# Will this change to a Trainium2 kernel pass its check?

The kernel runs 3 model parts in a row (opt, t5dec, granited) on the 8 cores of one Trainium2 chip. It is written with Tile and Bass and kept as a source tree under src/, which a build step joins into one file. The check builds it, runs it in the instruction-level simulator with the race detector on, and compares the outputs with a reference. The source before the change passes.

## The change

~~~diff
--- a/src/common/vectors.py
+++ b/src/common/vectors.py
@@ -1,10 +1,10 @@
 from src.common.consts import boot, const
 from src.common.kit import BF16, F32, G, J, P
 class ByFeature:
-    def __init__(self, kit, vectors):
-        self.kit, self.count = kit, {name: v.shape[0] for name, v in vectors.items()}
+    def __init__(self, kit, name, vectors, ring):
+        self.kit, self.name, self.count = kit, name, {name: v.shape[0] for name, v in vectors.items()}
         self.rows = J * sum(self.count.values())
-        self.raw = kit.arena.tile("row", [self.rows, 4 * P], BF16, 1)
+        self.raw = kit.arena.place(f"raw_{name}", kit.arena.plan[ring][0], [self.rows, 4 * P], BF16)
         at = 0
         for name, v in vectors.items():
             n = J * self.count[name]
@@ -16,7 +16,7 @@
         cols = self.raw[:].rearrange("n (p g) -> n g p", g=G)
         for g in range(G):
             kit.nc.tensor.transpose(ps[:, g * rows : (g + 1) * rows], cols[:, g, :], kit.ident[:rows, :rows])
-        out = const(kit, "v_features", [P, rows // J, J * G], F32)
+        out = const(kit, f"v_{self.name}", [P, rows // J, J * G], F32)
         kit.nc.vector.tensor_copy(out=out[:].rearrange("p n (j g) -> p (n j) g", g=G), in_=ps[:, : G * rows].rearrange("p (g n) -> p n g", g=G))
         at, parts = 0, {}
         for name, n in self.count.items():
--- a/src/opt/chain.py
+++ b/src/opt/chain.py
@@ -8,18 +8,21 @@
 from src.opt.config import CHUNKS, EPS, LAYERS, SCALE
 class Opt:
     def __init__(self, kit):
-        self.kit, self.xs, self.v, self.done, self.result = kit, None, None, Counter(), {}
+        self.kit, self.xs, self.v, self.done, self.result = kit, None, {}, Counter(), {}
         self.stage = Counter()
         self.hids = Permits(2)
     def own_tokens(self):
-        yield from self.kit.stream.need("optxown")
+        yield from self.kit.stream.need("optown")
         yield lambda: self.done[0, "projected"] > 0
         self.xs = intake.own_tokens(self.kit)
     def take_vectors(self, v):
-        kit, self.v = self.kit, v
+        kit = self.kit
+        self.v |= v
+        if "b_q" not in v:
+            return
         b = const(kit, "o_bq8", [P, LAYERS, 2], F32)
         kit.nc.vector.tensor_scalar(out=b[:], in0=v["b_q"], scalar1=SCALE, scalar2=None, op0=ALU.mult)
-        v["b_q"] = b
+        self.v["b_q"] = b
     def passed(self, l, *names):
         for n in names:
             self.done[l, n] += 1
@@ -45,7 +48,7 @@
             if l:
                 h = yield from self.normed(c, l, "g_a", "b_a")
             else:
-                h = yield from intake.normed(kit, c, lambda: self.v and (self.v["g_a"][:, 0, :], self.v["b_a"][:, 0, :]))
+                h = yield from intake.normed(kit, c, lambda: (self.v["g_a"][:, 0, :], self.v["b_a"][:, 0, :]))
             yield lambda: l == 0 or done[l - 1, "attended"] == CHUNKS
             if c == 0:
                 self.cache = attention.Cache(kit)
--- a/src/opt/intake.py
+++ b/src/opt/intake.py
@@ -5,10 +5,10 @@
 from src.common.weave import Soon
 from src.opt.config import CHUNKS, EPS
 OWN = CHUNKS * CHUNK.n
-STAGED = [("row", 0), ("t_ck", 0), ("t_cv", 0)]
+STAGED = ("t_ck", "t_cv", "row")
+WARM = 36
 def rows(kit, c):
-    ring, k = STAGED[c]
-    tile = kit.arena.place(f"x_rows{c}", kit.arena.plan[ring][k], [P, D], BF16)
+    tile = kit.arena.place(f"x_rows{c}", kit.arena.plan[STAGED[c]][0], [P, D], BF16)
     src = kit.ins["opt_x"][c * P : (c + 1) * P, :]
     kit.stream.fill(tile, [(tile[:, a : a + D // 2], src[:, a : a + D // 2]) for a in (0, D // 2)])
     return tile
@@ -16,14 +16,10 @@
     raw = kit.arena.place("x_raw", kit.arena.plan["o_hid"][0], [OWN, D], BF16)
     x, pid = kit.ins["opt_x"], kit.nc.sync.partition_id()
     spans = [(0, FIRST, 0), (FIRST, CHUNK.n - FIRST, CORES * FIRST)] + [(c * CHUNK.n, CHUNK.n, c * P) for c in (1, 2)]
-    for at, own, first in spans:
-        kit.nc.sync.dma_start(out=raw[at : at + own, :], in_=x[bass.ds(pid * own + first, own), :])
+    kit.stream.fill(raw, [(raw[at : at + own, :], x[bass.ds(pid * own + first, own), :]) for at, own, first in spans])
     return raw
-def plan(kit, *names):
-    for n in names:
-        kit.stream.plan(f"optx{n}", 0, lambda n=n: own_rows(kit) if n == "own" else rows(kit, n))
 def own_tokens(kit):
-    raw, ps, out = kit.stream.get("optxown"), kit.arena.turn(), []
+    raw, ps, out = kit.stream.get("optown"), kit.arena.turn(), []
     for k, cols in enumerate(by_feature(raw[:])):
         kit.flip(ps[:, k * OWN : (k + 1) * OWN], cols)
     turned = ps[:, : 16 * OWN].rearrange("p (k c i) -> p c k i", c=CHUNKS, i=CHUNK.n)
@@ -32,13 +28,18 @@
         kit.nc.vector.tensor_copy(out=CHUNK.grid(x[:]), in_=turned[:, c])
         out.append(x)
     return out
+def warm(kit):
+    acc = kit.arena.acc()
+    for n in range(WARM):
+        kit.nc.tensor.matmul(acc[:, :P], lhsT=kit.ident[:], rhs=kit.ident[:], start=True, stop=True)
 def normed(kit, c, gain_bias):
     nc, out = kit.nc, kit.boxes.full(c)
     yield from kit.stream.need(f"optx{c}")
     x = kit.stream.get(f"optx{c}")
     norm.rows(kit, x[:], EPS)
     yield Soon(5.5)
-    yield lambda: gain_bias() is not None
+    if not c:
+        warm(kit)
     gain, bias = gain_bias()
     order, cols, slots = kit.ident if c else kit.order_0, by_feature(x[:]), CHUNK.slots(out)
     for first in range(0, len(cols), 4):
--- a/src/opt/weights.py
+++ b/src/opt/weights.py
@@ -1,17 +1,18 @@
 from src.common import vectors
 from src.common.kit import G, J, P
-def features(kit):
-    return {n: kit.ins["opt_" + n] for n in ("g_a", "b_a", "b_o", "g_m", "b_m", "b_down")}
+FIRST_VECTORS = ("g_a", "b_a")
+def features(kit, first):
+    return {n: kit.ins["opt_" + n] for n in (FIRST_VECTORS if first else ("b_o", "g_m", "b_m", "b_down"))}
 def biases(kit):
-    i = kit.ins
-    rows = [i["opt_" + n].rearrange("l (a p) -> (l a) p", p=P) for n in ("b_q", "b_k", "b_v")]
-    parts = [vectors.interleaved(kit, "b_up", i["opt_b_up"]), vectors.transposed(kit, "b_qkv", rows)]
-    yield [next(p) for p in parts]
-    up, cols = [next(p) for p in parts]
-    v = {"b_up": up}
-    for n, name in enumerate(("b_q", "b_k", "b_v")):
-        v[name] = cols[:, 4 * n : 4 * n + 4].rearrange("p (l a) -> p l a", a=2)
-    yield v
+    rows = [kit.ins["opt_" + n].rearrange("l (a p) -> (l a) p", p=P) for n in ("b_q", "b_k", "b_v")]
+    part = vectors.transposed(kit, "b_qkv", rows)
+    yield next(part)
+    cols = next(part)
+    yield {n: cols[:, 4 * a : 4 * a + 4].rearrange("p (l a) -> p l a", a=2) for a, n in enumerate(("b_q", "b_k", "b_v"))}
+def hidden_biases(kit):
+    part = vectors.interleaved(kit, "b_up", kit.ins["opt_b_up"])
+    yield next(part)
+    yield {"b_up": next(part)}
 def by_feature(w):
     return w.rearrange("(j p g) n -> p j (g n)", j=J, g=G)
 def square(kit, w):
--- a/src/schedule.py
+++ b/src/schedule.py
@@ -37,7 +37,7 @@
     def __init__(self, kit):
         self.kit = kit
         consts.identity(kit)
-        self.features = ByFeature(kit, opt_weights.features(kit) | t5_weights.features(kit))
+        self.features = ByFeature(kit, "first", opt_weights.features(kit, True), "x_out")
         self.biases = opt_weights.biases(kit)
         next(self.biases)
         consts.make(kit)
@@ -46,11 +46,13 @@
         self.loads()
     def loads(self):
         kit = self.kit
-        intake.plan(kit, 0)
+        rows = [lambda c=c: kit.stream.plan(f"optx{c}", 0, lambda: intake.rows(kit, c)) for c in range(3)]
+        rows[0]()
         opt_weights.plan_attention(kit, 0, "vk")
-        intake.plan(kit, "own", 1)
+        rows[1]()
         opt_weights.plan_attention(kit, 0, "q")
-        intake.plan(kit, 2)
+        kit.stream.plan("optown", 0, lambda: intake.own_rows(kit))
+        rows[2]()
         opt_weights.plan_attention(kit, 0, "o")
         opt_weights.plan_up(kit, 0)
         kit.stream.plan("slower", 0, kit.stream.slower)
@@ -73,13 +75,19 @@
         for c in (1, 2):
             w.add(lambda c=c: CHUNKS + self.opt.stage[c], self.opt.chain(c))
         w.add(LATE, self.turn_vectors())
-        w.add(LATE, self.opt.own_tokens())
+        w.add(CHUNKS - 1, self.opt.own_tokens())
         w.add(LATE, self.outputs())
         w.run()
     def turn_vectors(self):
-        self.vectors = self.features.turn()
-        yield
-        self.opt.take_vectors(self.vectors | next(self.biases))
+        kit = self.kit
+        yield 1.9
+        self.opt.take_vectors(self.features.turn() | next(self.biases))
+        features = ByFeature(kit, "features", opt_weights.features(kit, False) | t5_weights.features(kit), "x_out")
+        biases = opt_weights.hidden_biases(kit)
+        next(biases)
+        yield 12.0
+        self.vectors = features.turn()
+        self.opt.take_vectors(self.vectors | next(biases))
     def prepare(self):
         kit = self.kit
         yield lambda: self.opt.done[0, "projected"] == 3
~~~

## Review

The diff moves the raw vector rows into the place of x_out and rewrites the weave in src/schedule.py. This look reads that file from the top: in what order do the vectors, the row loads, the chains and the outputs start, and who holds x_out?

~~~text
$ cat -n src/schedule.py | sed -n '1,80p'
1	from contextlib import ExitStack
2	from concourse import mybir
3	from src.common import collect, consts
4	from src.common.arena import Arena
5	from src.common.exchange import Exchange
6	from src.common.groups import CHUNK, FIRST
7	from src.common.kit import CORES, TABLES, P, Kit
8	from src.common.mailbox import Mailboxes
9	from src.common.pipeline import Pipeline
10	from src.common.stream import Stream
11	from src.common.vectors import ByFeature
12	from src.common.weave import Permits, Weaver
13	from src.granited import weights as granite_weights
14	from src.granited.layer import Granite
15	from src.layout import plan
16	from src.opt import intake
17	from src.opt import weights as opt_weights
18	from src.opt.chain import Opt
19	from src.t5dec import weights as t5_weights
20	from src.t5dec.layer import Layer as T5
21	SENDS = 60
22	E = mybir.EngineType
23	BY_HAND = {E.PE, E.Activation, E.DVE, E.Pool}
24	LOADS, CRITICAL, CHUNKS, SOURCE, KEYS, LATE = 0, 1, 10, 15, 16, 20
25	def run(tc, ins, outs):
26	    kit = Kit(tc, ins, outs)
27	    with ExitStack() as stack:
28	        kit.arena = Arena(kit, stack, plan())
29	        kit.boxes = Mailboxes(kit)
30	        kit.exchange = Exchange(kit, stack, kit.boxes.all, SENDS)
31	        kit.weaver, kit.stream, kit.pipeline = Weaver(kit), Stream(kit), Pipeline(kit)
32	        kit.rows, kit.scores = Permits(len(kit.arena.plan["row"])), Permits(2)
33	        stack.enter_context(tc.manual_schedule(engines=BY_HAND))
34	        kit.nc.scalar.preload_act_table_set(TABLES)
35	        Program(kit).run()
36	class Program:
37	    def __init__(self, kit):
38	        self.kit = kit
39	        consts.identity(kit)
40	        self.features = ByFeature(kit, opt_weights.features(kit) | t5_weights.features(kit))
41	        self.biases = opt_weights.biases(kit)
42	        next(self.biases)
43	        consts.make(kit)
44	        consts.masks(kit)
45	        self.opt = Opt(kit)
46	        self.loads()
47	    def loads(self):
48	        kit = self.kit
49	        intake.plan(kit, 0)
50	        opt_weights.plan_attention(kit, 0, "vk")
51	        intake.plan(kit, "own", 1)
52	        opt_weights.plan_attention(kit, 0, "q")
53	        intake.plan(kit, 2)
54	        opt_weights.plan_attention(kit, 0, "o")
55	        opt_weights.plan_up(kit, 0)
56	        kit.stream.plan("slower", 0, kit.stream.slower)
57	        t5_weights.plan_source_weights(kit)
58	        t5_weights.plan_source(kit, 0)
59	        opt_weights.plan_down(kit, 0)
60	        opt_weights.plan_attention(kit, 1, "vkqo")
61	        t5_weights.plan_source(kit, 1)
62	        opt_weights.plan_up(kit, 1)
63	        opt_weights.plan_down(kit, 1)
64	        for q in (2, 3):
65	            t5_weights.plan_source(kit, q)
66	        t5_weights.plan_layer(kit)
67	        granite_weights.plan(kit)
68	    def run(self):
69	        kit, w = self.kit, self.kit.weaver
70	        w.add(LOADS, kit.stream.loader())
71	        w.add(CRITICAL, self.critical())
72	        w.add(SOURCE, self.prepare())
73	        for c in (1, 2):
74	            w.add(lambda c=c: CHUNKS + self.opt.stage[c], self.opt.chain(c))
75	        w.add(LATE, self.turn_vectors())
76	        w.add(LATE, self.opt.own_tokens())
77	        w.add(LATE, self.outputs())
78	        w.run()
79	    def turn_vectors(self):
80	        self.vectors = self.features.turn()
~~~

The printed lines show line 32 counts kit.rows from the plan's row ring, and lines 47-77 show the order of loads and tasks; they did not show who holds x_out. Line 15 imports plan from src/layout.py. At what offsets do x_out, row, t_ck, t_cv and o_hid lie there?

~~~text
$ cat -n src/layout.py | sed -n '1,80p'
1	from src.common.consts import CONSTS
2	from src.common.mailbox import BOXES
3	from src.common.stream import SLOT
4	from src.granited.plan import RINGS as GRANITED
5	from src.opt import plan as opt
6	from src.t5dec import plan as t5
7	LIMIT = 212_700
8	KB = 1024
9	SHARED = [
10	    ("row", 4 * KB, 2),
11	    ("x_out", KB // 2, 4),
12	    ("n_sq", KB, 2),
13	    ("n_t", KB, 2),
14	    ("n_stat", 128, 8),
15	    ("n_part", 128, 4),
16	    ("a_stat", 32, 16),
17	]
18	def stack(plan, base, rings):
19	    for name, size, slots in rings:
20	        assert name not in plan and size % 32 == 0, name
21	        plan[name] = [base + k * size for k in range(slots)]
22	        base += size * slots
23	    return base
24	def slots(base, end):
25	    return [base + 2 * SLOT * k for k in range((end - base) // (2 * SLOT))]
26	def plan():
27	    out = {}
28	    boxes = stack(out, 0, CONSTS)
29	    source = stack(out, boxes, BOXES)
30	    shared = stack(out, source, t5.EARLY)
31	    early = stack(out, shared, SHARED)
32	    later = stack(out, early, opt.RINGS)
33	    assert stack(out, out["a_prob"][0], t5.SCORED) <= later
34	    stack(out, later, [("boot", KB // 2, 9)])
35	    tail = stack(out, later, t5.RINGS)
36	    end = stack(out, tail, opt.TAIL)
37	    assert stack(out, tail, GRANITED) <= end
38	    out["w"] = slots(-(-end // 32) * 32, LIMIT)
39	    out["w_attention"] = slots(source, shared) + slots(early, later)
40	    out["w_rest"] = slots(out["w_attention"][-1] + 2 * SLOT, tail)
41	    return out
~~~

src/layout.py lines 10-11 give x_out four slots of 512 bytes right after two row slots of 4 KB. A raw tile of 512 BF16 columns takes 1 KB, so it spans x_out slots 0 and 1. Lines 1-41 did not show t_ck, t_cv or o_hid. Which lines use x_out, row, v_features, t_ck, o_hid or CONSTS?

~~~text
$ grep -rnE 'x_out|"row"|v_features|"t_c[kv]"|"o_hid"|CONSTS|kit\.rows|def place|def const|def boot|boot\(|b_qkv|def acc|def turn|\.vectors\b' src
src/schedule.py:11:from src.common.vectors import ByFeature
src/schedule.py:32:        kit.rows, kit.scores = Permits(len(kit.arena.plan["row"])), Permits(2)
src/schedule.py:79:    def turn_vectors(self):
src/schedule.py:80:        self.vectors = self.features.turn()
src/schedule.py:82:        self.opt.take_vectors(self.vectors | next(self.biases))
src/schedule.py:86:        self.t5 = T5(kit, self.vectors)
src/schedule.py:92:        granite = Granite(self.kit, self.vectors["granite"][:, 0, :])
src/common/arena.py:14:    def place(self, name, offset, shape, dtype):
src/common/arena.py:24:    def acc(self):
src/common/arena.py:28:    def turn(self):
src/common/mailbox.py:3:BOXES = [("box_rows", 4096, 3), ("box_full", 4096, 3), ("box_hidden", 2048, 1), ("box_out", 4096, 2)]
src/common/mailbox.py:10:        self.out_tiles = [tile("box_out", 2048) for _ in range(2)]
src/common/project.py:2:def accumulate(kit, out, terms, start=True, stop=True):
src/common/consts.py:4:CONSTS = [("const", 32, 280)]
src/common/consts.py:5:def const(kit, name, shape, dtype):
src/common/consts.py:13:def boot(kit, width=P, dtype=F32, rows=P):
src/common/consts.py:17:    ones = kit.ones = boot(kit)
src/common/consts.py:33:    wide = boot(kit, grp.n)
src/common/consts.py:49:    zeros, plain = boot(kit), boot(kit)
src/common/consts.py:54:    token, mixed, own = boot(kit), boot(kit), boot(kit, 1)
src/common/vectors.py:7:        self.raw = kit.arena.tile("row", [self.rows, 4 * P], BF16, 1)
src/common/vectors.py:13:    def turn(self):
src/common/vectors.py:19:        out = const(kit, "v_features", [P, rows // J, J * G], F32)
src/common/vectors.py:29:    raw = boot(kit, n * m, BF16)
src/common/vectors.py:38:    raw = boot(kit, P, BF16)
src/common/collect.py:3:    x16 = kit.arena.tile("x_out", [P, grp.width], BF16, k)
src/common/collect.py:8:    yield kit.rows.free
src/common/collect.py:9:    slot = kit.rows.take()
src/common/collect.py:10:    rows = arena.tile("row", [grp.n, 2048], BF16, slot)
src/common/collect.py:25:    kit.rows.give(slot)
src/common/softmax.py:19:def turned(kit, prob, out, rows):
src/common/residual.py:8:    yield kit.rows.free
src/common/residual.py:9:    k = kit.rows.take()
src/common/residual.py:10:    y = arena.tile("row", [grp.total, 2048], BF16, k)
src/common/residual.py:18:    kit.rows.give(k)
src/t5dec/plan.py:2:    ("t_ck", 4096, 1),
src/t5dec/plan.py:3:    ("t_cv", 4096, 1),
src/t5dec/memory.py:7:        self.k = kit.arena.tile("t_ck", [P, 2, CORES * P], BF16)
src/t5dec/memory.py:8:        self.v = kit.arena.tile("t_cv", [P, CORES, COLS], BF16)
src/t5dec/memory.py:9:    def turn(self, tokens, out):
(64 lines in all)
~~~

The result cut at 40 lines but showed x_out at src/common/collect.py line 3 and the row permits in collect.py and residual.py; neither is touched by a permit for raw or x_rows. How does src/common/arena.py place a tile over bytes that another tile holds?

~~~text
$ cat -n src/common/arena.py | sed -n '1,45p'
1	from concourse import bass
2	from src.common.kit import BF16, F32, P
3	BANK = 2048
4	ACC, SCORE, TURN = (0, 1, 2), (3, 5), (7,)
5	class Arena:
6	    def __init__(self, kit, stack, plan):
7	        tc = kit.tc
8	        self.sbuf = stack.enter_context(tc.tile_pool(name="arena", bufs=1))
9	        self.psum = stack.enter_context(tc.tile_pool(name="banks", bufs=1, space=bass.MemoryType.PSUM))
10	        self.plan, self.count = plan, {}
11	    def next(self, ring, slots):
12	        n = self.count[ring] = self.count.get(ring, -1) + 1
13	        return n % slots
14	    def place(self, name, offset, shape, dtype):
15	        return self.sbuf.tile(list(shape), dtype, name=name, tag=name, offset=offset)
16	    def tile(self, ring, shape, dtype, k=None):
17	        offsets = self.plan[ring]
18	        if k is None:
19	            k = self.next(ring, len(offsets))
20	        return self.place(f"{ring}{k}", offsets[k], shape, dtype)
21	    def banks(self, kind, banks, shape, dtype, k=None):
22	        k = banks[self.next(kind, len(banks)) if k is None else k]
23	        return self.psum.tile(list(shape), dtype, name=f"{kind}{k}", tag=f"{kind}{k}", offset=k * BANK)
24	    def acc(self):
25	        return self.banks("acc", ACC, [P, 512], F32)
26	    def score(self, k):
27	        return self.banks("sc", SCORE, [P, 2, 512], F32, k)
28	    def turn(self):
29	        return self.banks("tp", TURN, [P, 1024], BF16)
~~~

The list showed that src/common/collect.py line 3 places x_out with index k, and that lines 8-25 take a row slot under kit.rows. When is the x_out tile written and sent, and which slot does k name?

~~~text
$ cat -n src/common/collect.py | sed -n '1,40p'
1	from src.common.kit import BF16, G, J, P
2	def rounded(kit, grp, x, k):
3	    x16 = kit.arena.tile("x_out", [P, grp.width], BF16, k)
4	    kit.nc.vector.tensor_copy(out=x16[:], in_=x[:])
5	    return x16
6	def send(kit, grp, x16, spans, when=None, after=None):
7	    arena = kit.arena
8	    yield kit.rows.free
9	    slot = kit.rows.take()
10	    rows = arena.tile("row", [grp.n, 2048], BF16, slot)
11	    dst = rows[:].rearrange("i (j p g) -> i j g p", j=J, g=G)
12	    own = grp.grid(x16[:])
13	    for half in range(2):
14	        ps = arena.turn()
15	        for a in range(8):
16	            kit.flip(ps[: grp.n, a * P : (a + 1) * P], own[:, 8 * half + a, :])
17	        for a in range(2):
18	            kit.evac(dst[:, 2 * half + a], ps[: grp.n, a * 512 : (a + 1) * 512].rearrange("i (g p) -> i g p", g=G))
19	        yield 3.0
20	    if when:
21	        yield when
22	    for first, n, out, box in spans:
23	        kit.exchange.gather(box, rows[first : first + n, :], "R i f -> S (R i) f", after and after())
24	        kit.stream.store(out, box)
25	    kit.rows.give(slot)
~~~

The list showed src/common/residual.py lines 8-18 taking and giving a row slot. The changed STAGED puts x_rows2 into row slot 0 of the plan. What in these lines keeps a residual tile off those bytes while x_rows2 is unread?

~~~text
$ cat -n src/common/residual.py | sed -n '1,40p'
1	from src.common.exchange import ROWS
2	from src.common.kit import ALU, BF16, F32, P, by_feature
3	from src.common.weave import Soon
4	SCATTER = 11.0
5	GATHER = 14.0
6	def send_sums(kit, grp, m, w, reads, c=0):
7	    arena = kit.arena
8	    yield kit.rows.free
9	    k = kit.rows.take()
10	    y = arena.tile("row", [grp.total, 2048], BF16, k)
11	    for n in range(4):
12	        cols = slice(n * 512, (n + 1) * 512)
13	        kit.pipeline.bank([(a, b[:, cols]) for a, b in zip(m, w)], y[:, cols], y, reads)
14	        if n < 3:
15	            yield Soon(0.0)
16	    rows = kit.boxes.rows(c)
17	    kit.exchange.scatter(rows, y[:], ROWS)
18	    kit.rows.give(k)
19	    yield Soon(SCATTER)
20	    return rows
21	def share(kit, grp, h, c=0):
22	    full = kit.boxes.full(c)
23	    kit.exchange.gather(full, h[:])
24	    yield GATHER
25	    return full
26	def fold(kit, grp, rows, x, new):
27	    ps = kit.arena.acc()
28	    for a, cols in enumerate(by_feature(rows)):
29	        kit.mm(ps[:, a * grp.n : (a + 1) * grp.n], cols, kit.pick[:])
30	    kit.nc.vector.tensor_tensor(out=new[:], in0=ps[:, : grp.width], in1=x[:], op=ALU.add)
31	    return new
32	def own(kit, grp, k):
33	    return kit.arena.tile(f"x_own_{grp.name}", [P, grp.width], F32, k)
34	def add_bias(kit, grp, x, bias, out):
35	    kit.nc.vector.tensor_tensor(out=grp.grid(out[:]), in0=grp.grid(x[:]), in1=grp.over_i(bias), op=ALU.add)
36	    return out
~~~

Lines 6-18 of residual.py guard row slots by kit.rows, with no mention of x_rows; which slot is taken first stays open. Line 34 of src/layout.py puts boot at later, where t5.RINGS also starts. Hazards named: x_rows2 over a residual row; raw over x_out; constants over capacity; optown over o_hid. How does consts.py hand out boot slots?

~~~text
$ cat -n src/common/consts.py | sed -n '1,75p'
1	from src.common.groups import CHUNK, FIRST
2	from src.common.kit import ALU, BF16, CORES, D, F32, P, X
3	MASKED = -1.0e30
4	CONSTS = [("const", 32, 280)]
5	def const(kit, name, shape, dtype):
6	    arena = kit.arena
7	    units = arena.plan["const"]
8	    need = -(-shape[-1] * (shape[1] if len(shape) == 3 else 1) * (4 if dtype == F32 else 2) // 32)
9	    at = arena.count.get("const", 0)
10	    assert at + need <= len(units), name
11	    arena.count["const"] = at + need
12	    return arena.place(name, units[at], shape, dtype)
13	def boot(kit, width=P, dtype=F32, rows=P):
14	    return kit.arena.tile("boot", [rows, width], dtype)
15	def identity(kit):
16	    nc = kit.nc
17	    ones = kit.ones = boot(kit)
18	    nc.vector.memset(ones[:], 1.0)
19	    kit.ident32 = const(kit, "c_ident", [P, P], F32)
20	    nc.gpsimd.affine_select(out=kit.ident32[:], in_=ones[:], pattern=[[-1, P]], base=0, channel_multiplier=1, compare_op=ALU.is_equal, fill=0.0)
21	    kit.ident = const(kit, "c_ident16", [P, P], BF16)
22	    nc.vector.tensor_copy(out=kit.ident[:], in_=kit.ident32[:])
23	def make(kit):
24	    nc, ones = kit.nc, kit.ones
25	    kit.mean = const(kit, "c_mean", [P, P], F32)
26	    nc.vector.tensor_scalar(out=kit.mean[:], in0=ones[:], scalar1=1.0 / D, scalar2=None, op0=ALU.mult)
27	    kit.eps = {}
28	    for e in (1e-5, 1e-6):
29	        kit.eps[e] = const(kit, f"c_eps{e}", [P, 1], F32)
30	        nc.vector.memset(kit.eps[e][:], e)
31	    kit.pick = pick(kit, CHUNK)
32	def pick(kit, grp):
33	    wide = boot(kit, grp.n)
34	    kit.nc.vector.tensor_reduce(out=wide[:], in_=kit.ident32[:].rearrange("p (r i) -> p i r", r=CORES), axis=X, op=ALU.add)
35	    out = const(kit, "c_pick", [P, grp.n], BF16)
36	    kit.nc.vector.tensor_copy(out=out[:], in_=wide[:])
37	    return out
38	def halves(kit, src, name):
39	    out = []
40	    for first in (0, 64):
41	        t = const(kit, f"{name}{first}", [P, P], BF16)
42	        for half in (0, 64):
43	            eng = kit.nc.vector if first == half else kit.nc.gpsimd
44	            eng.tensor_copy(out=t[half : half + 64, :], in_=src[first : first + 64, :])
45	        out.append(t)
46	    return out
47	def masks(kit):
48	    nc = kit.nc
49	    zeros, plain = boot(kit), boot(kit)
50	    nc.gpsimd.memset(zeros[:], 0.0)
51	    nc.gpsimd.affine_select(out=plain[:], in_=zeros[:], pattern=[[-1, P]], base=0, channel_multiplier=1, compare_op=ALU.is_ge, fill=MASKED)
52	    kit.half = halves(kit, kit.ident32, "c_half")
53	    kit.causal = halves(kit, plain, "c_causal")
54	    token, mixed, own = boot(kit), boot(kit), boot(kit, 1)
55	    grid = token[:].rearrange("p (r i) -> p r i", r=CORES)
56	    nc.gpsimd.iota(grid[:, :, :FIRST], pattern=[[FIRST, CORES], [1, FIRST]], base=0, channel_multiplier=0, allow_small_or_imprecise_dtypes=True)
57	    nc.gpsimd.iota(grid[:, :, FIRST:], pattern=[[CHUNK.n - FIRST, CORES], [1, CHUNK.n - FIRST]], base=CORES * FIRST, channel_multiplier=0, allow_small_or_imprecise_dtypes=True)
58	    nc.gpsimd.iota(own[:], pattern=[[0, 1]], base=0, channel_multiplier=1, allow_small_or_imprecise_dtypes=True)
59	    kit.order_0 = const(kit, "c_order_0", [P, P], BF16)
60	    nc.vector.tensor_scalar(out=kit.order_0[:], in0=token[:], scalar1=own[:], scalar2=None, op0=ALU.is_equal)
61	    nc.vector.tensor_tensor(out=mixed[:], in0=token[:], in1=kit.ident32[:], op=ALU.mult)
62	    nc.vector.tensor_reduce(out=own[:], in_=mixed[:], axis=X, op=ALU.add)
63	    nc.vector.tensor_scalar(out=mixed[:], in0=token[:], scalar1=own[:], scalar2=MASKED, op0=ALU.is_gt, op1=ALU.mult)
64	    kit.causal_0 = halves(kit, mixed, "c_causal_0")
~~~

Lines 1-29 of arena.py show that place takes an offset and no permit, so order over shared bytes is Tile's or the scheduler's. Which list holds t_ck, where is o_hid, how does Permits choose a slot, and which lines call send_sums, rounded and send?

~~~text
$ grep -rnE '^[A-Z_]+ = \[|"o_[a-z]+", [0-9A-Z]|class (Permits|Soon|Weaver)|self\.(free_|slots|left|held|idle|spare)|def (take|give|free)|\.pop\(|send_sums\(|rounded\(|collect\.send\(|def (rows|fill|need|get|loader|plan)\(|OPT_SLOT|^SLOT|^LAYERS|^CHUNKS' src
src/schedule.py:100:        self.x0 = collect.rounded(kit, CHUNK, opt.result[0], 0)
src/schedule.py:102:        self.x1 = collect.rounded(kit, CHUNK, x, 1)
src/schedule.py:115:        yield from collect.send(self.kit, CHUNK, self.x1, self.spans(self.kit.outs[1], box), lambda: self.granite.layer == 0)
src/schedule.py:122:        yield from collect.send(kit, CHUNK, self.x0, self.spans(y0, box.out_tiles[0]))
src/schedule.py:124:        self.late = [collect.rounded(kit, CHUNK, opt.result[c], 1 + c) for c in (1, 2)]
src/schedule.py:129:            yield from collect.send(kit, CHUNK, self.late[c - 1], [span], lull, lambda: kit.exchange.arrived)
src/common/norm.py:21:def rows(kit, x, eps):
src/common/mailbox.py:3:BOXES = [("box_rows", 4096, 3), ("box_full", 4096, 3), ("box_hidden", 2048, 1), ("box_out", 4096, 2)]
src/common/mailbox.py:12:    def rows(self, c):
src/common/stream.py:3:SLOT = 4096
src/common/stream.py:9:        self.open, self.held, self.views, self.tiles, self.due = list(range(len(self.offsets))), {}, {}, {}, {}
src/common/stream.py:14:    def plan(self, name, slots, load):
src/common/stream.py:18:    def loader(self):
src/common/stream.py:20:            name, slots, load = self.queue.pop(0)
src/common/stream.py:35:    def need(self, *names):
src/common/stream.py:38:    def get(self, name):
src/common/stream.py:40:    def free(self, *names):
src/common/stream.py:42:            self.open += self.held.pop(n)
src/common/stream.py:48:        k = self.open.pop(0)
src/common/stream.py:49:        self.held.setdefault(self.name, []).append(k)
src/common/stream.py:52:    def fill(self, tile, moves):
src/common/weave.py:1:class Soon(float):
src/common/weave.py:8:class Weaver:
src/common/weave.py:32:class Permits:
src/common/weave.py:35:    def free(self):
src/common/weave.py:37:    def take(self):
src/common/weave.py:38:        return self.open.pop(0)
src/common/weave.py:39:    def give(self, k):
src/common/consts.py:4:CONSTS = [("const", 32, 280)]
src/common/collect.py:2:def rounded(kit, grp, x, k):
src/common/exchange.py:3:GROUP = [list(range(CORES))]
src/common/softmax.py:2:def rows(kit, s, prob, stat="a_stat"):
src/common/residual.py:6:def send_sums(kit, grp, m, w, reads, c=0):
src/t5dec/layer.py:20:        rows = yield from residual.send_sums(self.kit, CHUNK, [m[:, a, :] for a in range(len(w))], w, reads)
src/t5dec/plan.py:1:EARLY = [
src/t5dec/plan.py:5:RINGS = [
src/t5dec/plan.py:13:SCORED = [
src/layout.py:9:SHARED = [
src/layout.py:26:def plan():
src/build.py:27:        n = todo.pop()
(57 lines in all)
~~~

The diff shows hunks of src/opt/chain.py at lines 8-25 and 45-51 of the old file. This look reads the whole chain: at which point does chunk 0 take a row slot, and must chunk 2 have read its rows before that?

~~~text
$ cat -n src/opt/chain.py | sed -n '1,80p'
1	from collections import Counter
2	from src.common import norm, residual
3	from src.common.consts import const
4	from src.common.groups import CHUNK
5	from src.common.kit import ALU, BF16, F32, P
6	from src.common.weave import Permits
7	from src.opt import attention, ffn, intake, weights
8	from src.opt.config import CHUNKS, EPS, LAYERS, SCALE
9	class Opt:
10	    def __init__(self, kit):
11	        self.kit, self.xs, self.v, self.done, self.result = kit, None, None, Counter(), {}
12	        self.stage = Counter()
13	        self.hids = Permits(2)
14	    def own_tokens(self):
15	        yield from self.kit.stream.need("optxown")
16	        yield lambda: self.done[0, "projected"] > 0
17	        self.xs = intake.own_tokens(self.kit)
18	    def take_vectors(self, v):
19	        kit, self.v = self.kit, v
20	        b = const(kit, "o_bq8", [P, LAYERS, 2], F32)
21	        kit.nc.vector.tensor_scalar(out=b[:], in0=v["b_q"], scalar1=SCALE, scalar2=None, op0=ALU.mult)
22	        v["b_q"] = b
23	    def passed(self, l, *names):
24	        for n in names:
25	            self.done[l, n] += 1
26	            if self.done[l, n] == CHUNKS:
27	                self.kit.stream.free(f"opt{l}{n}")
28	    def normed(self, c, l, gain, bias):
29	        h = self.kit.arena.tile("h_own", [P, CHUNK.width], BF16, c)
30	        pair = lambda: (self.v[gain][:, l, :], self.v[bias][:, l, :])
31	        yield from norm.layer_norm(self.kit, CHUNK, self.xs[c][:], pair, EPS, h[:], c)
32	        return (yield from residual.share(self.kit, CHUNK, h, c))
33	    def added(self, c, l, step, bias, m, name):
34	        kit, tiles = self.kit, range(m.shape[1])
35	        yield lambda: self.xs is not None
36	        new = residual.own(kit, CHUNK, 2 * c + step)
37	        residual.add_bias(kit, CHUNK, self.xs[c], self.v[bias][:, l, :], new)
38	        reads = [m, *kit.stream.tiles[name]]
39	        rows = yield from residual.send_sums(kit, CHUNK, [m[:, a, :] for a in tiles], kit.stream.get(name), reads, c)
40	        self.stage[c] += 1
41	        self.xs[c] = residual.fold(kit, CHUNK, rows, new, new)
42	    def chain(self, c):
43	        kit, s, done = self.kit, self.kit.stream, self.done
44	        for l in range(LAYERS):
45	            if l:
46	                h = yield from self.normed(c, l, "g_a", "b_a")
47	            else:
48	                h = yield from intake.normed(kit, c, lambda: self.v and (self.v["g_a"][:, 0, :], self.v["b_a"][:, 0, :]))
49	            yield lambda: l == 0 or done[l - 1, "attended"] == CHUNKS
50	            if c == 0:
51	                self.cache = attention.Cache(kit)
52	            names = [f"opt{l}{n}" for n in "qkv"]
53	            yield from s.need(*names)
54	            bias = {n: self.v[n][:, l, :] for n in ("b_q", "b_k", "b_v")}
55	            q = yield from attention.project(kit, h, c, [s.get(n) for n in names], bias, self.cache)
56	            done[l, "projected"] += 1
57	            self.passed(l, *"qkv")
58	            yield lambda: done[l, "projected"] > c
59	            mix = yield from attention.mix(kit, q, c, self.cache)
60	            done[l, "attended"] += 1
61	            yield from s.need(f"opt{l}o")
62	            yield from self.added(c, l, 1, "b_o", mix, f"opt{l}o")
63	            self.passed(l, "o")
64	            h = yield from self.normed(c, l, "g_m", "b_m")
65	            yield from s.need(f"opt{l}up")
66	            yield self.hids.free
67	            slot = self.hids.take()
68	            hid = yield from ffn.hidden(kit, h, s.get(f"opt{l}up"), self.v["b_up"][:, l, :], slot)
69	            self.passed(l, "up")
70	            yield from s.need(f"opt{l}down")
71	            yield from self.added(c, l, 0, "b_down", hid, f"opt{l}down")
72	            self.hids.give(slot)
73	            self.passed(l, "down")
74	        self.result[c] = self.xs[c]
~~~

chain.py line 58 lets chunk 0 go on toward send_sums with chunk 0 alone projected, and weave.py line 38 pops the first open slot. chain.py line 37 reads the bias named at line 62, b_o, which the change delivers later. These decide on the weaver's choice: how does src/common/weave.py rank tasks, numbers and lambdas, and which slot opens first?

~~~text
$ cat -n src/common/weave.py | sed -n '1,60p'
1	class Soon(float):
2	    pass
3	class Task:
4	    def __init__(self, gen, rank):
5	        self.gen, self.rank, self.ready, self.cond, self.soon = gen, rank, 0.0, None, False
6	    def runnable(self):
7	        return self.cond is None or self.cond()
8	class Weaver:
9	    def __init__(self, kit):
10	        self.kit, self.now, self.tasks = kit, 0.0, []
11	    def add(self, rank, gen):
12	        task = Task(gen, rank if callable(rank) else lambda: rank)
13	        task.ready = self.now
14	        self.tasks.append(task)
15	    def pick(self):
16	        able = [t for t in self.tasks if t.runnable()]
17	        assert able, f"at {self.now:.0f} us every task waits for another"
18	        self.now = max(self.now, min(t.ready for t in able))
19	        return min((t for t in able if t.ready <= self.now), key=lambda t: (not t.soon, t.rank()))
20	    def run(self):
21	        while self.tasks:
22	            task = self.pick()
23	            before = self.kit.pe
24	            try:
25	                item = next(task.gen)
26	            except StopIteration:
27	                self.tasks.remove(task)
28	                item = None
29	            self.now += self.kit.pe - before
30	            task.soon = isinstance(item, Soon)
31	            task.cond, task.ready = (item, self.now) if callable(item) else (None, self.now + (item or 0.0))
32	class Permits:
33	    def __init__(self, n):
34	        self.open = list(range(n))
35	    def free(self):
36	        return bool(self.open)
37	    def take(self):
38	        return self.open.pop(0)
39	    def give(self, k):
40	        self.open.append(k)
~~~

weave.py lines 34-38 open slot 0 first, so chunk 0's first residual tile takes row slot 0, where x_rows2 lies; lines 17-31 rank by Soon, then rank, and count PE time. Whether chunk 2 reads before that depends on need. Does src/common/stream.py model arrival by due, and what times do optx2 and opt0o get?

~~~text
$ cat -n src/common/stream.py | sed -n '1,70p'
1	import math
2	from src.common.kit import BF16, P
3	SLOT = 4096
4	PARTS = 4
5	class Stream:
6	    def __init__(self, kit):
7	        self.kit = kit
8	        self.offsets = kit.arena.plan["w"]
9	        self.open, self.held, self.views, self.tiles, self.due = list(range(len(self.offsets))), {}, {}, {}, {}
10	        self.lanes = [kit.tc.alloc_semaphore(f"lane{n}") for n in range(3)]
11	        self.loads, self.clock, self.queue = 0, 0.0, []
12	        self.run, self.pace = 512, 3.6
13	        self.stores, self.finished = [], False
14	    def plan(self, name, slots, load):
15	        self.queue.append((name, slots, load))
16	    def slower(self):
17	        self.lanes, self.run, self.pace = self.lanes[:2], 256, 4.8
18	    def loader(self):
19	        while self.queue:
20	            name, slots, load = self.queue.pop(0)
21	            if slots:
22	                yield lambda: len(self.open) >= slots
23	            self.name, self.tiles[name] = name, []
24	            self.views[name] = load()
25	            self.due[name] = self.clock
26	            yield
27	        self.finished = True
28	        for out, box in self.stores:
29	            self.kit.nc.sync.dma_start(out=out, in_=box)
30	    def store(self, out, box):
31	        if self.finished:
32	            self.kit.nc.sync.dma_start(out=out, in_=box)
33	        else:
34	            self.stores.append((out, box))
35	    def need(self, *names):
36	        yield lambda: all(n in self.views for n in names)
37	        yield max(0.0, max(self.due[n] for n in names) - self.kit.weaver.now)
38	    def get(self, name):
39	        return self.views[name]
40	    def free(self, *names):
41	        for n in names:
42	            self.open += self.held.pop(n)
43	            del self.views[n]
44	    def extend(self, offsets):
45	        self.open += range(len(self.offsets), len(self.offsets) + len(offsets))
46	        self.offsets = self.offsets + offsets
47	    def slot(self):
48	        k = self.open.pop(0)
49	        self.held.setdefault(self.name, []).append(k)
50	        self.tiles[self.name].append(self.kit.arena.place(f"w{k}", self.offsets[k], [P, SLOT], BF16))
51	        return self.tiles[self.name][-1]
52	    def fill(self, tile, moves):
53	        sync = self.kit.nc.sync
54	        lane = self.lanes[self.loads % len(self.lanes)]
55	        self.loads += 1
56	        size = sum(math.prod(src.shape) for _, src in moves) / (P * SLOT)
57	        self.clock = max(self.clock, self.kit.weaver.now) + self.pace * size
58	        with self.kit.tc.tile_critical(name=f"load{self.loads}", done={(lane, 16 * len(moves)): [tile]}):
59	            for out, src in moves:
60	                sync.dma_start(out=out, in_=src).then_inc(lane, 16)
61	    def flat(self, src):
62	        n, tile = src.shape[1], self.slot()
63	        ways = max(1, min(4, n // self.run))
64	        runs = [t.rearrange("p (r n) -> p r n", n=n if ways == 1 else self.run) for t in (tile[:, :n], src)]
65	        self.fill(tile, [[r[:, a::ways, :] for r in runs] for a in range(ways)])
66	        return tile[:, :n]
67	    def blocks(self, src):
68	        _, a, n = src.shape
69	        tile = self.slot()
70	        view = tile[:, : a * n].rearrange("p (a n) -> p a n", n=n)
~~~

stream.py lines 35-37 and 57 hold chunk 2 until optx2's due, which src/schedule.py places just before opt0o, so chunk 0's residual tile on row slot 0 can precede chunk 2's reads. What do the docs say of a tile placed over one whose reads come later in the program: a wait, a refusal or a stale read?

~~~text
$ grep -rnE 'overlap|stale|released? (tile|before|after|when)|after (its|the) release|deadlock|same (bytes|offset|slot|address)|waits? for (all|every|the) (reader|release|last)' docs
(library or docs, not printed)
~~~

How Tile treats a tile placed over one with later reads was not settled here. The row-slot hazard stays open in two points: the exact PE time before chunk 0's residual tile, and Tile's treatment of the overlap. Both are weighed in the trace. Does the check on the changed kernel end in a cycle of waits?

## Verdict

1. The change moves x_rows0, x_rows1 and x_rows2 to t_ck, t_cv and row slot 0, moves raw vectors to x_out, and splits their turning.
2. raw: 512 BF16 columns take 1 KB of the 2 KB in layout.py line 11. The second raw follows the first turn; the printed rounded calls at schedule.py 100 and 124 read results of the opt chains, the one at 102 a tile x. Likely safe.
3. Constants: consts.py line 8 gives the split outputs the same units as before, likely within 280.
4. v["b_o"] (chain.py 37) arrives after yields of 1.9 and 12.0, likely while chunk 0 waits for its weights. x_raw in o_hid is likely read before added, which needs xs (line 35). Both remain open.
5. Row slot 0 weighs most. Before, it held x_rows0, which chunk 0 read before its own send_sums. Now it holds x_rows2. Permits(2) opens slot 0 first (weave.py 34-38) and knows nothing of x_rows2; residual.py 9-10 places y there.
6. Chunk 0 needs its own projection (chain.py 58) and opt0o, planned directly after optx2. Chunk 2 waits for optx2, then Soon(5.5), and ranks behind chunk 0 except once its Soon is due, with chunk 1 ahead on a tie (weave.py 19). So y is likely placed before chunk 2's reads are issued.
7. y's write then likely waits for x_rows2's release, while its reads stand later in PE order behind work needing y: a cycle. Tile's treatment was not read, so a bad read remains possible.

Forecast: deadlock.

## The check

~~~text
tile_stack_opt_t5dec_granited.py: 44 modules, 1749 lines
E   concourse.bass_interp.DeadlockException: Deadlock detected!
E   Tile w2_1093 (needed by I-7346, InstRemoteWaitInc from src/common/stream.py:58) is waiting for a slot of tag 'w2' (without tag= or offset=, a tile's tag is its name) of pool 'arena' (bufs=1); all of that tag's slots are held by w2_197.
E   Tile w1_1101 (needed by I-7351, InstRemoteWaitInc from src/common/stream.py:58) is waiting for a slot of tag 'w1' (without tag= or offset=, a tile's tag is its name) of pool 'arena' (bufs=1); all of that tag's slots are held by w1_185.
E   Tile w0_1109 (needed by I-7356, InstRemoteWaitInc from src/common/stream.py:58) is waiting for a slot of tag 'w0' (without tag= or offset=, a tile's tag is its name) of pool 'arena' (bufs=1); all of that tag's slots are held by w0_179.
E   Tile w10_1554 (needed by I-7401, InstRemoteWaitInc from src/common/stream.py:58) is waiting for a slot of tag 'w10' (without tag= or offset=, a tile's tag is its name) of pool 'arena' (bufs=1); all of that tag's slots are held by w10_275.
E   Tile w3_1651 (needed by I-7458, InstRemoteWaitInc from src/common/stream.py:58) is waiting for a slot of tag 'w3' (without tag= or offset=, a tile's tag is its name) of pool 'arena' (bufs=1); all of that tag's slots are held by w3_219.
E   Tile w4_2092 (needed by I-7515, InstRemoteWaitInc from src/common/stream.py:58) is waiting for a slot of tag 'w4' (without tag= or offset=, a tile's tag is its name) of pool 'arena' (bufs=1); all of that tag's slots are held by w4_227.
E   Tile w5_2104 (needed by I-7520, InstRemoteWaitInc from src/common/stream.py:58) is waiting for a slot of tag 'w5' (without tag= or offset=, a tile's tag is its name) of pool 'arena' (bufs=1); all of that tag's slots are held by w5_235.
E   Tile w6_2486 (needed by I-7577, InstRemoteWaitInc from src/common/stream.py:58) is waiting for a slot of tag 'w6' (without tag= or offset=, a tile's tag is its name) of pool 'arena' (bufs=1); all of that tag's slots are held by w6_243.
E   Tile w7_2494 (needed by I-7582, InstRemoteWaitInc from src/common/stream.py:58) is waiting for a slot of tag 'w7' (without tag= or offset=, a tile's tag is its name) of pool 'arena' (bufs=1); all of that tag's slots are held by w7_251.
E   Tile w11_2502 (needed by I-7587, InstRemoteWaitInc from src/common/stream.py:58) is waiting for a slot of tag 'w11' (without tag= or offset=, a tile's tag is its name) of pool 'arena' (bufs=1); all of that tag's slots are held by w11_1077.
E   Tile w12_2510 (needed by I-7592, InstRemoteWaitInc from src/common/stream.py:58) is waiting for a slot of tag 'w12' (without tag= or offset=, a tile's tag is its name) of pool 'arena' (bufs=1); all of that tag's slots are held by w12_1085.
E   Tile w8_4707 (needed by I-8013, InstRemoteWaitInc from src/common/stream.py:58) is waiting for a slot of tag 'w8' (without tag= or offset=, a tile's tag is its name) of pool 'arena' (bufs=1); all of that tag's slots are held by w8_259.
E   Tile row0_809 (needed by I-7259, InstRemoteWaitInc from src/common/pipeline.py:9) is waiting for a slot of tag 'row0' (without tag= or offset=, a tile's tag is its name) of pool 'arena' (bufs=1); live tiles on the bytes of that tag's free slots: x_rows2_213.
E   If the tiles on a line above must be live at the same time, raise bufs= for their tag or give some of them another tag.
E   If tiles on the same bytes must be live at the same time, give one of them other bytes, for example with offset= or a larger ring window.
Core 0 deadlocked waiting for tile slot w2_1093 (space=SB, bytes=1048576, tag=Some("w2_arena_95")) in I-7346
Core 0 deadlocked waiting for tile slot w1_1101 (space=SB, bytes=1048576, tag=Some("w1_arena_95")) in I-7351
Core 0 deadlocked waiting for tile slot w0_1109 (space=SB, bytes=1048576, tag=Some("w0_arena_95")) in I-7356
Core 0 deadlocked waiting for tile slot w10_1554 (space=SB, bytes=1048576, tag=Some("w10_arena_95")) in I-7401
Core 0 deadlocked waiting for tile slot w3_1651 (space=SB, bytes=1048576, tag=Some("w3_arena_95")) in I-7458
Core 0 deadlocked waiting for tile slot w4_2092 (space=SB, bytes=1048576, tag=Some("w4_arena_95")) in I-7515
Core 0 deadlocked waiting for tile slot w5_2104 (space=SB, bytes=1048576, tag=Some("w5_arena_95")) in I-7520
Core 0 deadlocked waiting for tile slot w6_2486 (space=SB, bytes=1048576, tag=Some("w6_arena_95")) in I-7577
Core 0 deadlocked waiting for tile slot w7_2494 (space=SB, bytes=1048576, tag=Some("w7_arena_95")) in I-7582
Core 0 deadlocked waiting for tile slot w11_2502 (space=SB, bytes=1048576, tag=Some("w11_arena_95")) in I-7587
Core 0 deadlocked waiting for tile slot w12_2510 (space=SB, bytes=1048576, tag=Some("w12_arena_95")) in I-7592
Core 0 deadlocked waiting for tile slot w8_4707 (space=SB, bytes=1048576, tag=Some("w8_arena_95")) in I-8013
Core 0 deadlocked waiting for tile slot row0_809 (space=SB, bytes=524288, tag=Some("row0_arena_95")) in I-7259
(cores stuck: [0]; every core's waits and its program are in check.log)
1 failed
~~~

## Finding the cause

The run showed a deadlock of tile slots at the build: row0_809, needed at src/common/pipeline.py line 9, waits for bytes that x_rows2_213 holds live. A cure may put x_rows2 in t_cv and x_rows0 in the row slot. In src/schedule.py, when does prepare build the later users of t_ck and t_cv?

~~~text
$ cat -n src/schedule.py | sed -n '66,125p'
66	        for q in (2, 3):
67	            t5_weights.plan_source(kit, q)
68	        t5_weights.plan_layer(kit)
69	        granite_weights.plan(kit)
70	    def run(self):
71	        kit, w = self.kit, self.kit.weaver
72	        w.add(LOADS, kit.stream.loader())
73	        w.add(CRITICAL, self.critical())
74	        w.add(SOURCE, self.prepare())
75	        for c in (1, 2):
76	            w.add(lambda c=c: CHUNKS + self.opt.stage[c], self.opt.chain(c))
77	        w.add(LATE, self.turn_vectors())
78	        w.add(CHUNKS - 1, self.opt.own_tokens())
79	        w.add(LATE, self.outputs())
80	        w.run()
81	    def turn_vectors(self):
82	        kit = self.kit
83	        yield 1.9
84	        self.opt.take_vectors(self.features.turn() | next(self.biases))
85	        features = ByFeature(kit, "features", opt_weights.features(kit, False) | t5_weights.features(kit), "x_out")
86	        biases = opt_weights.hidden_biases(kit)
87	        next(biases)
88	        yield 12.0
89	        self.vectors = features.turn()
90	        self.opt.take_vectors(self.vectors | next(biases))
91	    def prepare(self):
92	        kit = self.kit
93	        yield lambda: self.opt.done[0, "projected"] == 3
94	        self.t5 = T5(kit, self.vectors)
95	        kit.weaver.add(LATE, self.late_constants())
96	        yield
97	        yield from self.t5.mem.task()
98	    def late_constants(self):
99	        yield 60.0
100	        granite = Granite(self.kit, self.vectors["granite"][:, 0, :])
101	        yield 20.0
102	        granite.make()
103	        self.granite = granite
104	        self.kit.weaver.add(KEYS, self.granite.keys())
105	    def critical(self):
106	        kit, opt = self.kit, self.opt
107	        yield from opt.chain(0)
108	        self.x0 = collect.rounded(kit, CHUNK, opt.result[0], 0)
109	        x = yield from self.t5.task(self.x0, self.leave_attention)
110	        self.x1 = collect.rounded(kit, CHUNK, x, 1)
111	        yield lambda: self.late is not None
112	        kit.stream.extend(kit.arena.plan["w_rest"])
113	        kit.weaver.add(KEYS, self.t5_rows())
114	        yield from self.granite.task(CHUNK.grid(self.x1[:])[:, :, :FIRST], kit.outs[2][:, :])
115	    def leave_attention(self):
116	        assert self.opt.done[1, "attended"] == 3
117	        self.kit.stream.extend(self.kit.arena.plan["w_attention"])
118	    def spans(self, y, box):
119	        n = CORES * FIRST
120	        return [(0, FIRST, y[:n, :], box[:n, :]), (FIRST, CHUNK.n - FIRST, y[n:P, :], box[n:, :])]
121	    def t5_rows(self):
122	        box = self.kit.boxes.out_tiles[1]
123	        yield from collect.send(self.kit, CHUNK, self.x1, self.spans(self.kit.outs[1], box), lambda: self.granite.layer == 0)
124	        yield 8.0
125	        self.granite.own(box[: CORES * FIRST, :])
~~~

The lines of src/opt/intake.py named in the diff hold STAGED and normed. This look reads src/opt/intake.py whole in its changed state: does chunk 0 issue its last read of x before normed returns, so that its row slot is read out before chunk 0 reaches send_sums?

~~~text
$ cat -n src/opt/intake.py | sed -n '1,60p'
1	from concourse import bass
2	from src.common import norm, residual
3	from src.common.groups import CHUNK, FIRST
4	from src.common.kit import ACT, ALU, BF16, CORES, D, P, by_feature
5	from src.common.weave import Soon
6	from src.opt.config import CHUNKS, EPS
7	OWN = CHUNKS * CHUNK.n
8	STAGED = ("t_ck", "t_cv", "row")
9	WARM = 36
10	def rows(kit, c):
11	    tile = kit.arena.place(f"x_rows{c}", kit.arena.plan[STAGED[c]][0], [P, D], BF16)
12	    src = kit.ins["opt_x"][c * P : (c + 1) * P, :]
13	    kit.stream.fill(tile, [(tile[:, a : a + D // 2], src[:, a : a + D // 2]) for a in (0, D // 2)])
14	    return tile
15	def own_rows(kit):
16	    raw = kit.arena.place("x_raw", kit.arena.plan["o_hid"][0], [OWN, D], BF16)
17	    x, pid = kit.ins["opt_x"], kit.nc.sync.partition_id()
18	    spans = [(0, FIRST, 0), (FIRST, CHUNK.n - FIRST, CORES * FIRST)] + [(c * CHUNK.n, CHUNK.n, c * P) for c in (1, 2)]
19	    kit.stream.fill(raw, [(raw[at : at + own, :], x[bass.ds(pid * own + first, own), :]) for at, own, first in spans])
20	    return raw
21	def own_tokens(kit):
22	    raw, ps, out = kit.stream.get("optown"), kit.arena.turn(), []
23	    for k, cols in enumerate(by_feature(raw[:])):
24	        kit.flip(ps[:, k * OWN : (k + 1) * OWN], cols)
25	    turned = ps[:, : 16 * OWN].rearrange("p (k c i) -> p c k i", c=CHUNKS, i=CHUNK.n)
26	    for c in range(CHUNKS):
27	        x = residual.own(kit, CHUNK, 2 * c)
28	        kit.nc.vector.tensor_copy(out=CHUNK.grid(x[:]), in_=turned[:, c])
29	        out.append(x)
30	    return out
31	def warm(kit):
32	    acc = kit.arena.acc()
33	    for n in range(WARM):
34	        kit.nc.tensor.matmul(acc[:, :P], lhsT=kit.ident[:], rhs=kit.ident[:], start=True, stop=True)
35	def normed(kit, c, gain_bias):
36	    nc, out = kit.nc, kit.boxes.full(c)
37	    yield from kit.stream.need(f"optx{c}")
38	    x = kit.stream.get(f"optx{c}")
39	    norm.rows(kit, x[:], EPS)
40	    yield Soon(5.5)
41	    if not c:
42	        warm(kit)
43	    gain, bias = gain_bias()
44	    order, cols, slots = kit.ident if c else kit.order_0, by_feature(x[:]), CHUNK.slots(out)
45	    for first in range(0, len(cols), 4):
46	        acc, tiles = kit.arena.acc(), range(first, first + 4)
47	        parts = [acc[:, (k - first) * P : (k - first + 1) * P] for k in tiles]
48	        for k, part in zip(tiles, parts):
49	            kit.mm(part, cols[k], order[:])
50	        for k, part in zip(tiles, parts):
51	            g, b = gain[:, k : k + 1], bias[:, k : k + 1]
52	            if first % 8:
53	                nc.scalar.activation(out=slots[k], in_=CHUNK.tokens(part), func=ACT.Identity, scale=g, bias=b)
54	            else:
55	                nc.vector.tensor_scalar(out=slots[k], in0=CHUNK.tokens(part), scalar1=g, scalar2=b, op0=ALU.mult, op1=ALU.add)
56	    yield Soon(1.0)
57	    return out
~~~

src/schedule.py lines 93-94 build the T5 layer after three projections, and src/opt/intake.py lines 39-57 issue a chunk's reads of x before normed returns. So x_rows0 is read before chunk 0 can take a row slot, and x_rows2 in t_cv before the memory task. Does that order of places clear the cycle?

The message names row0_809, needed at src/common/pipeline.py line 9, waiting while x_rows2_213 is live on its bytes. STAGED in src/opt/intake.py line 8 sets this off: it puts x_rows2 into row slot 0. Permits (weave.py lines 34-38) hand out slot 0 first, and residual.py lines 9-10 place chunk 0's tile there. chain.py line 58 lets chunk 0 go on once it alone is projected, so the tile was likely built before chunk 2's reads at intake.py line 49. The tile waits for x_rows2's release, and chunk 2's reads likely stand behind work that needs the tile; the stuck weight tiles likely follow from that. x_rows0 in the row slot is read before chunk 0 reaches send_sums.

~~~diff
--- a/src/opt/intake.py
+++ b/src/opt/intake.py
@@ -5,7 +5,7 @@
 from src.common.weave import Soon
 from src.opt.config import CHUNKS, EPS
 OWN = CHUNKS * CHUNK.n
-STAGED = ("t_ck", "t_cv", "row")
+STAGED = ("row", "t_ck", "t_cv")
 WARM = 36
 def rows(kit, c):
     tile = kit.arena.place(f"x_rows{c}", kit.arena.plan[STAGED[c]][0], [P, D], BF16)
~~~

The build likely finds no cycle, since row slot 0 then holds x_rows0, read by chunk 0 before its first residual tile, and x_rows2 is read before the T5 memory fills t_cv. The check likely passes, with no race and no wrong values.

~~~text
tile_stack_opt_t5dec_granited.py: 44 modules, 1749 lines
Relative error of output 0 in the simulator: 5.108e-03
Relative error of output 1 in the simulator: 6.655e-03
Relative error of output 2 in the simulator: 7.549e-03
1 passed
~~~

## Why

In the changed src/opt/intake.py, STAGED put x_rows2, the input rows of chunk 2, on row slot 0. Permits in src/common/weave.py hands out slot 0 first and takes no account of x_rows2, and send_sums in src/common/residual.py places its tile on the slot it gets. The build stopped in a deadlock of tile slots: row0_809 waited while x_rows2_213 was live on its bytes. Reordering STAGED to row, t_ck, t_cv, with nothing else altered, made the check pass, which bears out the placement. The runs do not isolate which instructions closed the cycle, and the patch moved all three row tiles at once. In these versions, row slot 0 failed under chunk 2's rows and held under chunk 0's, whose reads are issued before chunk 0's own send_sums.

Read before the verdict: src/schedule.py:1-80, src/layout.py:1-80, src/common/arena.py:1-45, src/common/collect.py:1-40, src/common/residual.py:1-40, src/common/consts.py:1-75, src/opt/chain.py:1-80, src/common/weave.py:1-60, src/common/stream.py:1-70.
